# Will this change to a Trainium2 kernel pass its check?

The kernel runs 3 model parts in a row (gemma1b, dsv2, olmo1) on the 8 cores of one Trainium2 chip. It is written with Tile and Bass and kept as a source tree under src/, which a build step joins into one file. The check builds it, runs it in the instruction-level simulator with the race detector on, and compares the outputs with a reference. The source before the change passes.

## The change

~~~diff
--- a/src/dsv2/mlp.py
+++ b/src/dsv2/mlp.py
@@ -50,10 +50,11 @@
     e = k.banks.free[bank] = act_copy(k, out, y) if n % 2 else copy(k.dve, out, y)
     k.m["d_y part", g, n] = e
     if g and quad:
-        k.m["d_y", g, i] = [k.exchange.scatter(dst[:, :, i, :], src[:, :, i, :], "R p S c -> S p R c", after=[k.m["d_y part", g, n - 1], e])]
+        after = [k.m["d_y part", g, n - 1], e, k.m["y1T"]]
+        k.m["d_y", g, i] = [k.exchange.scatter(dst[:, :, i, :], src[:, :, i, :], "R p S c -> S p R c", after=after)]
 def send_first(k):
     src, dst, word = k.sb["d_y_src0"], k.sb["d_y_dst0"], "R p S i c -> S p R i c"
-    after = [*(k.m["d_y part", 0, n] for n in range(4)), k.m["xg", 1]]
+    after = [*(k.m["d_y part", 0, n] for n in range(4)), k.m["d_mix", 1]]
     sends = [k.exchange.scatter(dst[rows], src[rows], word, after=after) for rows in (slice(0, FIRST), slice(FIRST, 128))]
     k.m["d_y first"], k.m["d_y", 0, 0], k.m["d_y", 0, 1] = sends[0], sends, sends
 def _sums(k, g, bank, tokens, tiles):
--- a/src/dsv2/out.py
+++ b/src/dsv2/out.py
@@ -29,8 +29,7 @@
     dve.wait(t, k.m["gains"])
     by_tile = lambda a: a.rearrange("p (m t) -> p m t", m=2)
     a = k.banks.free[turn_bank] = tt(dve, by_tile(sb["xg_src"][:, g, 0:256]), by_tile(turned), over_tokens(k.g["d_m"], 128), ALU.mult)
-    before = [k.m["y0b", 2]] if g else []
-    k.m["xg", g] = k.exchange.gather(sb[f"xg{g}"].bitcast(I32)[:], sb["xg_src"].bitcast(I32)[:, g, :], "R p c -> S p R c", after=[a, k.m["x2 sums", g], *before])
+    k.m["xg", g] = k.exchange.gather(sb[f"xg{g}"].bitcast(I32)[:], sb["xg_src"].bitcast(I32)[:, g, :], "R p c -> S p R c", after=[a, k.m["x2 sums", g]])
     dve.wait(k.m["x2 sums", g])
     k.m["x2", g] = k.banks.free[bank] = copy(dve, sb["x2"][:, g, :], k.banks.acc(bank, 128, 256))
 def scales(k, g):
--- a/src/dsv2/plan.py
+++ b/src/dsv2/plan.py
@@ -19,8 +19,8 @@
     row("D", 0, ("lat_sq0", [128, 4, 128], BF), ("lat_r0", [128, 128], F32), ("d_prob0", [128, 2, 128], F32), ("d_probn0", [128, 2, 128], BF),
         ("d_probT0", [128, 2, 128], BF), ("d_v", [128, 2, 256], BF), ("d_mix0", [128, 8, 2, 128], BF))
     row("D", 8704, ("lat_sq1", [128, 4, 128], BF), ("lat_r1", [128, 128], F32), ("d_probn1", [128, 2, 256], BF), ("d_probT1", [128, 2, 256], BF))
-    row("D", 13280, ("d_mix1", [128, 8, 2, 128], BF))
-    row("D", 17376, ("xg1", [128, 8, 258], BF))
+    row("D", 13312, ("d_mix1", [128, 8, 2, 128], BF))
+    row("D", 49344, ("xg1", [128, 8, 258], BF))
     row("C", 41088, ("d_prob1", [128, 2, 256], F32))
     row("D", 27136, ("xg0", [128, 8, 258], BF), ("xg_src", [128, 2, 258], BF))
     row("D", 2560, ("x2_sq", [128, 2, 256], BF))
@@ -28,7 +28,6 @@
     row("D", 1024, ("d_a", [128, FF + PAD], BF))
     row("D", 3584, ("y1_tok", [128, 2, 256], BF), *((f"d_hid{g}", [128, 6, EACH], BF) for g in range(GROUPS)), ("x2b", [128, 2, 256], BF))
     row("D", 7680, ("y1f", [48, 256], BF))
-    row("D", 8704, *((f"d_y_src{g}", [128, 8, 2, EACH], BF) for g in range(GROUPS)))
-    for g, place_ in enumerate((21536, 32768)):
-        row("D", place_, (f"d_y_dst{g}", [128, 8, 2, EACH], BF))
+    for name, place_ in (("src0", 12800), ("src1", 17408), ("dst0", 8704), ("dst1", 32768)):
+        row("D", place_, (f"d_y_{name}", [128, 8, 2, EACH], BF))
 
--- a/src/phases/dsv2.py
+++ b/src/phases/dsv2.py
@@ -1,20 +1,20 @@
 from src.common import act_tables
+from src.common.warm import warm
 from src.dsv2 import attend, inputs, lift, mlp, out, project
 from src.gemma1b import finish
 from src.gemma1b import mlp as g_mlp
 from src.phases.mlp import late, late_gelu
 def stream_before(k):
     inputs.load_up(k, "gate", 0, after=[k.m["x1", 2], k.m["y_attn", 1]])
-    inputs.load_up(k, "gate", 4, after=k.m["y", 0].ready)
-    inputs.load_up(k, "gate", 8, 12, after=k.m["y", 1].ready)
+    inputs.load_up(k, "gate", 4, 8, after=k.m["y", 0].ready)
 def stream_behind(k, sent):
     if sent == "kvT":
         inputs.load_tiles(k, "w_o", 0, 16, k.m["kvT", 0].ready)
-        inputs.load_up(k, "up", 0, 4, after=k.m["w parts", 1].read)
-    elif sent == "d_mix":
-        inputs.load_up(k, "up", 8, 12, after=k.m["d_mix", 0].read)
+        inputs.load_up(k, "gate", 12)
+        inputs.load_up(k, "up", 0, 4, 8, after=k.m["w parts", 1].read)
     else:
-        inputs.load_down(k, k.m["xg", 0].read)
+        inputs.load_up(k, "up", 12, after=k.m["xg", 0].read)
+        inputs.load_down(k, ())
 def projections(k, g, banks):
     project.rotary(k, g, banks[0])
     for part, bank in zip((2, 0), banks[1:]):
@@ -35,6 +35,7 @@
     stream_behind(k, "kvT")
     late(k, 5)
     late(k, 6)
+    warm(k, 6, 2)
     lift.latent_squares(k, 0)
     for h, bank in ((0, 6), (1, 7)):
         lift.keys(k, 0, h, bank)
@@ -55,7 +56,6 @@
     project.query(k, 1, 1, banks[3])
     for h in (0, 1):
         attend.mix(k, 0, h, h)
-    stream_behind(k, "d_mix")
     take_projections(k, 1, banks, (7, 2))
     for g in (0, 1):
         finish.spread_rows(k, g)
@@ -63,6 +63,7 @@
     late_gelu(k)
 def second_half(k):
     out.seed(k, 0, 3)
+    warm(k, 8, 0)
     lift.latent_squares(k, 1)
     out.w_o(k, 0, 3)
     out.take(k, 0, 3)
--- a/src/phases/last.py
+++ b/src/phases/last.py
@@ -11,19 +11,18 @@
     mlp.hidden(k, 0, 0)
     for n in range(3):
         inputs.load_keys(k, n, k.m["up done", 2])
+    finish.start(k, 2, 6)
+    mlp.up(k, 0, 1, 0)
+    mlp.turn_hidden(k, 0, 0, True)
     out.w_o(k, 1, 4)
     out.take(k, 1, 4)
-    mlp.up(k, 0, 1, 0, 0, 8)
-    finish.start(k, 2, 6)
-    mlp.up(k, 0, 1, 0, 8)
-    mlp.turn_hidden(k, 0, 0, True)
     finish.late_scale(k, 6)
-    mlp.up(k, 0, 1, 1)
+    mlp.up(k, 0, 1, 1, 0, 4)
+    out.send(k, 1, 4, 5)
+    mlp.up(k, 0, 1, 1, 4)
     mlp.hidden(k, 0, 1)
     stream_for_olmo1(k)
     banks = (6, 7, 4, 5)
-    finish.late_end(k, 7)
-    out.send(k, 1, 4, 5)
     for n in (0, 1):
         mlp.down(k, 0, n, banks[n], (0,))
     mlp.turn_hidden(k, 0, 1, False)
@@ -32,6 +31,7 @@
     for n in range(4):
         mlp.down(k, 0, n, banks[n], (1,))
     mlp.send_first(k)
+    finish.late_end(k, 0)
 def stream_for_olmo1(k):
     for i in range(3):
         inputs.load_projection(k, i, [k.m["rows", "y0_0"], k.m["rows", "y0_1"], k.m["down 1", 2], k.m["seeded", 1]])
~~~

## Review

The change moves tiles in src/dsv2/plan.py, drops or swaps waits in mlp.py and out.py, and reorders both phases. Where do the rows of region D in src/dsv2/plan.py place each tile before the change?

~~~text
$ cat -n src/dsv2/plan.py | sed -n '1,60p'
1	from src.common.kit import BF, F32
2	from src.dsv2.config import EACH, FF, GROUPS, PAD
3	def place(k):
4	    row = k.sb.row
5	    row("C", 0, ("d_wq", [128, 9, 384], BF), ("d_wkv", [128, 9, 192], BF), ("d_lift", [128, 4, 512], BF), ("d_wo", [128, 16, 256], BF),
6	        ("d_down", [128, 6, 2048], BF))
7	    at = row("C", 24704, ("d_wq_raw", [128, 16, 384], BF), ("d_wkv_raw", [128, 16, 192], BF))
8	    assert at <= k.sb.at["d_down"] + 5 * 4096
9	    row("A", 0, ("d_gate", [128, 16 * FF], BF), ("d_up", [128, 16 * FF], BF))
10	    at = row("D", 43712, *((f"yr{h}", [128, 8, 11, 16], BF) for h in (0, 1)),
11	             *((f"kvT{h}", [128, 512], BF) for h in (0, 1)), *((f"kv_src{h}", [128, 64], BF) for h in (0, 1)),
12	             *((f"k_raw{h}", [128, 128], BF) for h in (0, 1)))
13	    at = row("D", at, ("qn", [128, 2, 256], BF), ("q_raw", [128, 256], BF), ("q_rot", [128, 256], BF), ("d_t1", [128, 128], F32),
14	        ("d_t2", [128, 128], F32), ("d_cosT", [128, 256], BF), ("d_sinT", [128, 256], BF), ("d_mix_src", [128, 2, 128], BF),
15	        ("k_rot", [128, 256], BF), ("kn", [128, 2, 256], BF), ("fold", [128, 384], F32))
16	    assert k.sb.at["fold"] == 58304 and at <= 60096
17	    row("D", 56768, ("fold2", [128, 384], F32))
18	    row("D", 60096, ("x2", [128, 2, 256], F32))
19	    row("D", 0, ("lat_sq0", [128, 4, 128], BF), ("lat_r0", [128, 128], F32), ("d_prob0", [128, 2, 128], F32), ("d_probn0", [128, 2, 128], BF),
20	        ("d_probT0", [128, 2, 128], BF), ("d_v", [128, 2, 256], BF), ("d_mix0", [128, 8, 2, 128], BF))
21	    row("D", 8704, ("lat_sq1", [128, 4, 128], BF), ("lat_r1", [128, 128], F32), ("d_probn1", [128, 2, 256], BF), ("d_probT1", [128, 2, 256], BF))
22	    row("D", 13280, ("d_mix1", [128, 8, 2, 128], BF))
23	    row("D", 17376, ("xg1", [128, 8, 258], BF))
24	    row("C", 41088, ("d_prob1", [128, 2, 256], F32))
25	    row("D", 27136, ("xg0", [128, 8, 258], BF), ("xg_src", [128, 2, 258], BF))
26	    row("D", 2560, ("x2_sq", [128, 2, 256], BF))
27	    row("D", 42176, ("d_th", [128, 384], F32))
28	    row("D", 1024, ("d_a", [128, FF + PAD], BF))
29	    row("D", 3584, ("y1_tok", [128, 2, 256], BF), *((f"d_hid{g}", [128, 6, EACH], BF) for g in range(GROUPS)), ("x2b", [128, 2, 256], BF))
30	    row("D", 7680, ("y1f", [48, 256], BF))
31	    row("D", 8704, *((f"d_y_src{g}", [128, 8, 2, EACH], BF) for g in range(GROUPS)))
32	    for g, place_ in enumerate((21536, 32768)):
33	        row("D", place_, (f"d_y_dst{g}", [128, 8, 2, EACH], BF))
~~~

Region D held d_mix1 at 13280 and xg1 at 17376. Hazards opened: new neighbours of xg1, d_mix1 and the d_y tiles, lost y0b wait. Who reads and writes them in dsv2/mlp.py?

~~~text
$ cat -n src/dsv2/mlp.py | sed -n '1,80p'
1	from src.common.kit import ACT, ALU
2	from src.common.ops import act_copy, activate, copy, mm, stt, tt, turn
3	from src.dsv2.config import FF, PAD, PARTS
4	BANKS = ((0, 2), (1, 3))
5	FIRST = 48
6	def pad_hidden(k):
7	    k.pool.wait(k.m["d_prob", 0, 0], k.m["d_prob", 0, 1])
8	    k.m["d_zeros"] = k.pool.done(k.nc.gpsimd.memset(k.sb["d_a"][:, FF : FF + PAD], 0.0))
9	def up(k, g, part, which, k0=0, k1=16):
10	    sb, w, bank, (h0, n) = k.sb, ("d_gate", "d_up")[which], BANKS[part][which], PARTS[part]
11	    k.pe.wait(k.m[w], k.m["xg", g], k.banks.free[bank] if k0 == 0 else None)
12	    for kt in range(k0, k1):
13	        t = mm(k, k.banks.acc(bank, 128, n), sb[f"xg{g}"][:, kt // 2, 128 * (kt % 2) : 128 * (kt % 2) + 128],
14	               sb[w][:, FF * kt + h0 : FF * kt + h0 + n], kt == 0, kt == 15, mark=kt == k1 - 1)
15	    k.m["d_up", g, part, which] = t
16	def hidden(k, g, part):
17	    sb, (gate, up_), (h0, n) = k.sb, BANKS[part], PARTS[part]
18	    a, th = sb["d_a"][:, h0 : h0 + n], sb["d_th"][:, 0:n]
19	    k.act.wait(k.m["d_up", g, part, 0], k.m["x2_half", g], k.m.get("d_th free"))
20	    t = activate(k, th, k.banks.acc(gate, 128, n), ACT.Tanh, scale=sb[f"x2_half{g}"][:])
21	    k.dve.wait(t, k.m["turned", 0, part] if g else None)
22	    s = k.banks.free[gate] = k.m["d_th free"] = stt(k.dve, a, th, 1.0, k.banks.acc(gate, 128, n), ALU.add, ALU.mult)
23	    k.dve.wait(s, k.m["d_up", g, part, 1], k.m["x2_square", g])
24	    k.m["d_hid rows", g, part] = k.banks.free[up_] = stt(k.dve, a, k.banks.acc(up_, 128, n), sb[f"x2_square{g}"][:], a, ALU.mult, ALU.mult)
25	def turn_hidden(k, g, part, on_act):
26	    sb, bank = k.sb, BANKS[part][0]
27	    k.pe.wait(k.m["d_hid rows", g, part], k.m["d_zeros"], k.banks.free[bank])
28	    for j in range(3):
29	        at = 128 * (3 * part + j)
30	        t = turn(k, k.banks.turn(bank, 128, 128, 128 * j), sb["d_a"][:, at : at + 128], k.c["ident"], mark=j == 2)
31	    k.m["turned", g, part] = t
32	    out, src = sb[f"d_hid{g}"][:, 3 * part : 3 * part + 3, :], k.banks.turn(bank, 128, 384).rearrange("p (j t) -> p j t", j=3)
33	    lane = k.act if on_act else k.dve
34	    lane.wait(t)
35	    k.m["d_hid", g, part] = k.banks.free[bank] = act_copy(k, out, src) if on_act else copy(k.dve, out, src)
36	def down(k, g, n, bank, parts=(0, 1)):
37	    sb, (i, quad) = k.sb, divmod(n, 2)
38	    y = k.banks.acc(bank, 128, 512).rearrange("p (s c) -> p s c", s=4)
39	    k.pe.wait(k.m["d_down"], k.banks.free[bank] if parts[0] == 0 else None)
40	    for part in parts:
41	        k.pe.wait(k.m["d_hid", g, part])
42	        for j in range(3 * part, 3 * part + 3):
43	            w = sb["d_down"][:, j, :].rearrange("p (s i c) -> p i s c", s=8, i=2)[:, i, 4 * quad : 4 * quad + 4, :]
44	            t = mm(k, y, sb[f"d_hid{g}"][:, j, :], w, j == 0, j == 5, mark=j == 3 * part + 2)
45	    if parts[-1] == 0:
46	        return
47	    src, dst = sb[f"d_y_src{g}"], sb[f"d_y_dst{g}"]
48	    lane, out = (k.dve, k.act)[n % 2], src[:, 4 * quad : 4 * quad + 4, i, :]
49	    lane.wait(t)
50	    e = k.banks.free[bank] = act_copy(k, out, y) if n % 2 else copy(k.dve, out, y)
51	    k.m["d_y part", g, n] = e
52	    if g and quad:
53	        k.m["d_y", g, i] = [k.exchange.scatter(dst[:, :, i, :], src[:, :, i, :], "R p S c -> S p R c", after=[k.m["d_y part", g, n - 1], e])]
54	def send_first(k):
55	    src, dst, word = k.sb["d_y_src0"], k.sb["d_y_dst0"], "R p S i c -> S p R i c"
56	    after = [*(k.m["d_y part", 0, n] for n in range(4)), k.m["xg", 1]]
57	    sends = [k.exchange.scatter(dst[rows], src[rows], word, after=after) for rows in (slice(0, FIRST), slice(FIRST, 128))]
58	    k.m["d_y first"], k.m["d_y", 0, 0], k.m["d_y", 0, 1] = sends[0], sends, sends
59	def _sums(k, g, bank, tokens, tiles):
60	    count = tiles[-1] + 1 - tiles[0]
61	    y = k.banks.acc(bank, tokens, 128 * count)
62	    for r in range(8):
63	        t = mm(k, y, k.c["ident"][0:tokens, 0:tokens], k.sb[f"d_y_dst{g}"][0:tokens, r, tiles[0] : tiles[-1] + 1, :], r == 0, r == 7, mark=r == 7)
64	    return y, t
65	def first_rows(k, bank, turn_bank):
66	    sb = k.sb
67	    k.pe.wait(k.m["d_y first"], k.banks.free[bank])
68	    y, t = _sums(k, 0, bank, FIRST, (0, 1))
69	    k.dve.wait(t, k.m["x2", 0])
70	    a = k.banks.free[bank] = tt(k.dve, sb["y1f"][:], y, sb["x2"][0:FIRST, 0, :], ALU.add)
71	    k.pe.wait(a, k.banks.free[turn_bank])
72	    for m in (0, 1):
73	        t = turn(k, k.banks.turn(turn_bank, 128, FIRST, FIRST * m), sb["y1f"][:, 128 * m : 128 * m + 128], k.c["ident"][0:FIRST, 0:FIRST], mark=m == 1)
74	    k.dve.wait(t)
75	    k.m["y1 first"] = k.banks.free[turn_bank] = copy(k.dve, sb["y1_first"][:], k.banks.turn(turn_bank, 128, 2 * FIRST).rearrange("p (m t) -> p m t", m=2))
76	def rows(k, g, bank, tiles=(0, 1)):
77	    sb, cols = k.sb, slice(128 * tiles[0], 128 * tiles[-1] + 128)
78	    k.pe.wait([k.m["d_y", g, i] for i in tiles], k.banks.free[bank])
79	    y, t = _sums(k, g, bank, 128, tiles)
80	    k.dve.wait(t, k.m["x2", g])
~~~

The printed plan placed xg_src after xg0 from 27136 in D. What orders the gather into xg0 and xg1, and what does the removed y0b wait stand between, in dsv2/out.py?

~~~text
$ cat -n src/dsv2/out.py | sed -n '1,47p'
1	import concourse.bass as bass
2	from src.common.kit import ACT, ALU, F32, I32, X
3	from src.common.norms import over_tokens
4	from src.common.ops import activate, copy, mm, stt, ts, tt, turn
5	from src.dsv2.config import EPS, YT
6	def seed(k, g, bank):
7	    sb, x2 = k.sb, k.banks.acc(bank, 128, 256)
8	    k.pe.wait(k.m["y0 side", g], k.m["ones"], k.banks.free[bank])
9	    mm(k, x2, sb["ones"][:], sb["zero"][:].to_broadcast([128, 256]), True, False)
10	    for m in (0, 1):
11	        y = sb[f"y0_side{g}"][:, bass.ds((k.pe_pid * 2 + m) % YT, 1), :].rearrange("p o t -> p (o t)")
12	        k.m["seeded", g] = mm(k, x2[:, 128 * m : 128 * m + 128], y, k.c["ident"], False, False, mark=m == 1)
13	def w_o(k, g, bank):
14	    sb, x2 = k.sb, k.banks.acc(bank, 128, 256)
15	    k.pe.wait(k.m["d_mix", g], k.m["loaded", "d_wo"])
16	    for j in range(16):
17	        k.m["d_out", g] = mm(k, x2, sb[f"d_mix{g}"][:, j // 2, j % 2, :], sb["d_wo"][:, j, :], False, j == 15, mark=j == 15)
18	def take(k, g, bank):
19	    sb, dve, x2 = k.sb, k.dve, k.banks.acc(bank, 128, 256)
20	    dve.wait(k.m["d_out", g])
21	    a = k.m["x2b", g] = copy(dve, sb["x2b"][:, g, :], x2)
22	    k.act.wait(a)
23	    k.m["x2 sums", g] = activate(k, sb["x2_sq"][:, g, :], x2, ACT.Square, accum=sb["xg_src"].bitcast(F32)[:, g, 128:129])
24	def send(k, g, bank, turn_bank):
25	    sb, dve, turned = k.sb, k.dve, k.banks.turn(turn_bank, 128, 256)
26	    k.pe.wait(k.m["x2b", g], k.banks.free[turn_bank])
27	    for m in (0, 1):
28	        t = turn(k, turned[:, 128 * m : 128 * m + 128], sb["x2b"][:, g, 128 * m : 128 * m + 128], k.c["ident"], mark=m == 1)
29	    dve.wait(t, k.m["gains"])
30	    by_tile = lambda a: a.rearrange("p (m t) -> p m t", m=2)
31	    a = k.banks.free[turn_bank] = tt(dve, by_tile(sb["xg_src"][:, g, 0:256]), by_tile(turned), over_tokens(k.g["d_m"], 128), ALU.mult)
32	    before = [k.m["y0b", 2]] if g else []
33	    k.m["xg", g] = k.exchange.gather(sb[f"xg{g}"].bitcast(I32)[:], sb["xg_src"].bitcast(I32)[:, g, :], "R p c -> S p R c", after=[a, k.m["x2 sums", g], *before])
34	    dve.wait(k.m["x2 sums", g])
35	    k.m["x2", g] = k.banks.free[bank] = copy(dve, sb["x2"][:, g, :], k.banks.acc(bank, 128, 256))
36	def scales(k, g):
37	    sb = k.sb
38	    total, half, square = (sb.tiny(f"x2_{n}{g}", [128, 1], F32)[:] for n in ("total", "half", "square"))
39	    k.dve.wait(k.m["xg", g])
40	    parts = sb[f"xg{g}"].bitcast(F32)[:, :, 128:129].rearrange("p r c -> p c r")
41	    a = k.dve.done(k.nc.vector.tensor_reduce(out=total, in_=parts, axis=X, op=ALU.add))
42	    k.dve.wait(a)
43	    a = ts(k.dve, total, total, 4.0 / 2048, ALU.mult, 4 * EPS, ALU.add)
44	    k.pool.wait(a, k.pool.last)
45	    a = k.m["x2_half", g] = tt(k.pool, half, total, sb["minus_half"][:], ALU.pow)
46	    k.dve.wait(a)
47	    k.m["x2_square", g] = stt(k.dve, square, half, 2.0, half, ALU.mult, ALU.mult)
~~~

The printed plan gives places but not the phase order. In what order does src/phases/last.py call finish, mlp.up, out.take and out.send, and with which banks?

~~~text
$ cat -n src/phases/last.py | sed -n '1,80p'
1	from src.common.warm import warm
2	from src.dsv2 import mlp, out
3	from src.gemma1b import finish
4	from src.olmo1 import attend, inputs, project
5	from src.olmo1 import out as o_out
6	from src.phases.keys import turn_keys
7	def first_group(k):
8	    out.scales(k, 0)
9	    mlp.up(k, 0, 0, 0)
10	    mlp.up(k, 0, 0, 1)
11	    mlp.hidden(k, 0, 0)
12	    for n in range(3):
13	        inputs.load_keys(k, n, k.m["up done", 2])
14	    out.w_o(k, 1, 4)
15	    out.take(k, 1, 4)
16	    mlp.up(k, 0, 1, 0, 0, 8)
17	    finish.start(k, 2, 6)
18	    mlp.up(k, 0, 1, 0, 8)
19	    mlp.turn_hidden(k, 0, 0, True)
20	    finish.late_scale(k, 6)
21	    mlp.up(k, 0, 1, 1)
22	    mlp.hidden(k, 0, 1)
23	    stream_for_olmo1(k)
24	    banks = (6, 7, 4, 5)
25	    finish.late_end(k, 7)
26	    out.send(k, 1, 4, 5)
27	    for n in (0, 1):
28	        mlp.down(k, 0, n, banks[n], (0,))
29	    mlp.turn_hidden(k, 0, 1, False)
30	    for n in (2, 3):
31	        mlp.down(k, 0, n, banks[n], (0,))
32	    for n in range(4):
33	        mlp.down(k, 0, n, banks[n], (1,))
34	    mlp.send_first(k)
35	def stream_for_olmo1(k):
36	    for i in range(3):
37	        inputs.load_projection(k, i, [k.m["rows", "y0_0"], k.m["rows", "y0_1"], k.m["down 1", 2], k.m["seeded", 1]])
38	    for part in (0, 1):
39	        inputs.load_values(k, part, [k.m["query", 1, 1], k.m["kn", 1, 1], k.m["d_v", 1]])
40	    for part in (2, 3):
41	        inputs.load_values(k, part, k.m["d_out", 1])
42	def second_group(k):
43	    project.prepare(k)
44	    finish.turn_rows(k, 2, (6, 7))
45	    for part in (4, 5):
46	        inputs.load_values(k, part, k.m["y0 read"])
47	    inputs.load_wo(k, k.m["d_mix", 1].read)
48	    out.scales(k, 1)
49	    mlp.up(k, 1, 0, 0)
50	    mlp.up(k, 1, 0, 1)
51	    mlp.hidden(k, 1, 0)
52	    mlp.first_rows(k, 7, 6)
53	    project.send(k)
54	    mlp.up(k, 1, 1, 0)
55	    mlp.turn_hidden(k, 1, 0, True)
56	    mlp.up(k, 1, 1, 1)
57	    mlp.hidden(k, 1, 1)
58	    turn_keys(k, (4, 5), 0, 1)
59	    mlp.turn_hidden(k, 1, 1, True)
60	    turn_keys(k, (6, 7, 4, 5), 2, 3, 4, 5, 6, 7, 8)
61	    mlp.rows(k, 0, 6)
62	def olmo1(k):
63	    project.center(k, 4)
64	    turn_keys(k, (7, 5), 9, 10, on_act=True)
65	    project.token_scales(k, 4)
66	    mlp.down(k, 1, 0, 0)
67	    project.project(k, 5)
68	    project.spread_scales(k, 4)
69	    mlp.down(k, 1, 1, 1)
70	    project.rotate(k, 4, 5)
71	    turn_keys(k, (7,), 11)
72	    mlp.down(k, 1, 2, 2)
73	    for name in ("y0_0", "y0_1", "y0_2"):
74	        k.finished.output(k.sp, name)
75	    attend.scores(k, 0, 96, 4)
76	    attend.turn_scores(k, 4, 5, 6)
77	    attend.softmax(k, 5, 6)
78	    mlp.down(k, 1, 3, 3)
79	    attend.turn_probs(k, 5, 6)
80	    attend.mix(k, 0, 4)
~~~

The printed plan covers the dsv2 tiles of D but not those of other models. Which other rows place tiles in region D, and at what offsets?

~~~text
$ grep -rnE 'row\(|\.at\[|EACH =|^(EACH|FF|PAD|FIRST|GROUPS)' src
src/olmo1/plan.py:4:    row("B", 0, ("o_kT", [128, 96, 128], BF), ("o_w", [128, 3, 16, 256], BF))
src/olmo1/plan.py:5:    at = row("C", 0, ("o_v0", [128, 64, 128], BF), ("o_c", [128, 16, 48], BF), ("o_sq", [128, 16, 48], BF), ("o_mix", [128, 8, 2, 48], BF))
src/olmo1/plan.py:7:    row("A", 44160, ("y1T", [128, 8, 2, 48], BF))
src/olmo1/plan.py:8:    row("D", 46016, ("y1_first", [128, 2, 48], BF))
src/olmo1/plan.py:9:    row("D", 36864, ("o_v1", [128, 16, 128], BF))
src/olmo1/plan.py:10:    at = row("D", 46272, ("o_v2", [128, 16, 128], BF), ("o_wo", [128, 16, 256], BF))
src/olmo1/plan.py:12:    at = row("D", 27168, ("o_e", [96, 128], F32), ("o_p", [96, 128], BF), ("o_pT", [128, 96], BF), ("o_qk", [128, 4, 48], BF),
src/olmo1/plan.py:15:    row("D", 25632, ("o_cg", [128, 16, 48], BF))
src/olmo1/plan.py:16:    row("D", 31232, ("o_s", [128, 96], F32))
src/gemma1b/config.py:8:PAD = 128 * 7 - FF
src/gemma1b/config.py:10:GROUPS, EACH = 3, 16
src/gemma1b/inputs.py:20:def _by_row(k, name):
src/gemma1b/inputs.py:24:    batch.load(*_by_row(k, name))
src/gemma1b/inputs.py:27:    k.m[name] = k.stream.load(*_by_row(k, name), after)
src/gemma1b/plan.py:6:    row("A", 0, ("x_tok", [128, 3, 1152], BF), ("xT", [128, 9, 384], BF), ("w_k", [128, 9, 256], BF), ("w_v", [128, 9, 256], BF),
src/gemma1b/plan.py:9:    row("B", 0, ("w_gate", [128, KT * FF + PAD], BF), ("w_up", [128, KT * FF + PAD], BF), ("w_down", [128, 7, 1152], BF))
src/gemma1b/plan.py:10:    row("B", 24576, *((f"y0_side{g}", [128, KT, 128], BF) for g in (0, 1)))
src/gemma1b/plan.py:11:    row("D", 43712, ("y0_rows0", [128, 1152], BF))
src/gemma1b/plan.py:12:    row("D", 58560, ("y0_rows1", [128, 768], BF))
src/gemma1b/plan.py:13:    row("D", 59840, ("pairs", [128, 64], BF), ("pairs8", [64, 32], BF))
src/gemma1b/plan.py:15:    row("C", 22656, ("junk", [128, 3, 1152], BF), ("x48", [48, 1152], BF))
src/gemma1b/plan.py:16:    at = row("D", 0, ("mask", [128, 2, 384], BF), ("cos", [128, 3, 128], BF), ("sin", [128, 3, 128], BF), ("head_gains", [1, 512], BF),
src/gemma1b/plan.py:21:    at = row("D", at, ("mixT", [128, 2, 192], BF), ("cos_q", [128, 2, 128], BF), ("sin_q", [128, 2, 128], BF))
src/gemma1b/plan.py:23:    at = row("D", 32768, ("xo", [128, KT, OWN], BF), ("x1", [128, KT, OWN], F32), ("nsq", [128, KT, OWN], BF), ("yg", [128, KT, OWN], F32))
src/gemma1b/plan.py:25:        at = row("D", at, (f"h_src{g}", [128, KT, EACH], BF), (f"yr_src{g}", [128, KT + 2, EACH], BF))
src/gemma1b/plan.py:26:    at = row("D", at, ("y0_tok", [16, 1152], BF))
src/gemma1b/plan.py:29:        row("D", BLOCK * g + 4096, (f"y_src{g}", [128, 1152], BF), (f"y_dst{g}", [128, 1152], BF))
src/gemma1b/plan.py:30:    row("D", BLOCK * 2, ("hT2", [128, 8, KT, EACH], BF), ("hid2", [128, 7, 128], BF), ("gate2", [128, 7, 128], BF))
src/gemma1b/plan.py:31:    at = row("D", 43712, *((f"hT{g}", [128, 8, KT, EACH], BF) for g in (0, 1)), *((f"hid{g}", [128, 7, 128], BF) for g in (0, 1)),
src/common/arena.py:18:        self.at[name], self.bytes[name] = at, (start + at, start + at + size)
src/common/arena.py:28:    def row(self, zone, at, *items):
src/dsv2/config.py:6:PAD = 128 * 6 - FF
src/dsv2/config.py:8:GROUPS, EACH = 2, 128
src/dsv2/mlp.py:5:FIRST = 48
src/dsv2/plan.py:5:    row("C", 0, ("d_wq", [128, 9, 384], BF), ("d_wkv", [128, 9, 192], BF), ("d_lift", [128, 4, 512], BF), ("d_wo", [128, 16, 256], BF),
src/dsv2/plan.py:7:    at = row("C", 24704, ("d_wq_raw", [128, 16, 384], BF), ("d_wkv_raw", [128, 16, 192], BF))
src/dsv2/plan.py:8:    assert at <= k.sb.at["d_down"] + 5 * 4096
src/dsv2/plan.py:9:    row("A", 0, ("d_gate", [128, 16 * FF], BF), ("d_up", [128, 16 * FF], BF))
src/dsv2/plan.py:10:    at = row("D", 43712, *((f"yr{h}", [128, 8, 11, 16], BF) for h in (0, 1)),
src/dsv2/plan.py:13:    at = row("D", at, ("qn", [128, 2, 256], BF), ("q_raw", [128, 256], BF), ("q_rot", [128, 256], BF), ("d_t1", [128, 128], F32),
(56 lines in all)
~~~

The listing stopped at 40 of 56 lines; xg1 moves to 49344, where yr of region D ends and kvT begins, and d_y_src0 moves over d_mix1. Does src/common/arena.py check overlap or order accesses by itself?

~~~text
$ cat -n src/common/arena.py | sed -n '1,41p'
1	from concourse import mybir
2	BASE = 16512
3	ZONES = {"CONST": (0, 8192), "A": (8192, 46080), "B": (54272, 49152), "C": (103424, 47232), "D": (150656, 62176)}
4	SIZE = {mybir.dt.bfloat16: 2, mybir.dt.float32: 4}
5	class Arena:
6	    def __init__(self, nc):
7	        self.nc, self.tensors, self.tiny_at = nc, {}, ZONES["CONST"][0]
8	        self.at = {}
9	        self.bytes = {}
10	        self.used = set()
11	        nc.alloc_sbuf_tensor("arena", [128, sum(size for _, size in ZONES.values()) // 2], mybir.dt.bfloat16)
12	    def put(self, name, shape, dtype, zone, at):
13	        size = SIZE[dtype]
14	        for n in shape[1:]:
15	            size *= n
16	        start, room = ZONES[zone]
17	        assert at % 32 == 0 and at + size <= room, (name, zone, at, size, room)
18	        self.at[name], self.bytes[name] = at, (start + at, start + at + size)
19	        self.tensors[name] = self.nc.alloc_sbuf_tensor_at(name, list(shape), dtype, offset=BASE + start + at)
20	        return self.tensors[name]
21	    def tiny(self, name, shape, dtype):
22	        size = SIZE[dtype]
23	        for n in shape[1:]:
24	            size *= n
25	        at, self.tiny_at = self.tiny_at, self.tiny_at + (size + 31) // 32 * 32
26	        self.used.add(name)
27	        return self.put(name, shape, dtype, "CONST", at)
28	    def row(self, zone, at, *items):
29	        for name, shape, dtype in items:
30	            size = SIZE[dtype]
31	            for n in shape[1:]:
32	                size *= n
33	            self.put(name, shape, dtype, zone, at)
34	            at += (size + 31) // 32 * 32
35	        return at
36	    def sharing(self, name):
37	        first, end = self.bytes[name]
38	        return {n for n in self.used if self.bytes[n][0] < end and self.bytes[n][1] > first}
39	    def __getitem__(self, name):
40	        self.used.add(name)
41	        return self.tensors[name]
~~~

The listing showed o_v2 at 46272 followed by o_wo, which the new xg1 at 49344 may share, but not their load waits. What does src/olmo1/inputs.py wait for before each load?

~~~text
$ cat -n src/olmo1/inputs.py | sed -n '1,16p'
1	from src.common.stream import tiles
2	def _slots(cache, first, count):
3	    return cache[first // 2 : (first + count) // 2].rearrange("b h s e -> s (b h) e")
4	def load_keys(k, n, after=(), ahead=None):
5	    rows = k.ins["olmo1_k_past"][16 * n : 16 * n + 16].rearrange("b h s e -> (b h s) e").rearrange("(g p i) e -> p g (i e)", p=128, i=8)
6	    out = k.sb["o_kT"][:, 32 * n : 32 * n + 32, :].rearrange("p (g i) e -> p g (i e)", g=4)
7	    k.m["keys", n] = k.stream.pieces([(out[:, g, :], rows[:, g, :]) for g in range(4)], after, run=1024, ahead=ahead)
8	def load_projection(k, i, after, ahead=None):
9	    w = k.ins[f"olmo1_w_{'qkv'[i]}"]
10	    k.m["o_w", i] = k.stream.pieces([(k.sb["o_w"][:, i, k0 : k0 + 4], tiles(w, k0, k0 + 4)) for k0 in range(0, 16, 4)], after, ahead=ahead)
11	def load_values(k, part, after=(), ahead=None):
12	    out = k.sb["o_v0"][:, 16 * part : 16 * part + 16, :] if part < 4 else k.sb[f"o_v{part - 3}"][:]
13	    src = _slots(k.ins["olmo1_v_past"], 16 * part, 16)
14	    k.m["o_v", part] = k.stream.pieces([(out[:, i : i + 8, :], src[:, i : i + 8, :]) for i in (0, 8)], after, ahead=ahead)
15	def load_wo(k, after):
16	    k.m["o_wo"] = k.stream.load(k.sb["o_wo"][:], tiles(k.ins["olmo1_w_o"], 0, 16), after)
~~~

The diff shows out.send moved ahead of mlp.hidden and late_end moved last. What banks and marks do late_scale, late_end, start and turn_rows use in src/gemma1b/finish.py?

~~~text
$ cat -n src/gemma1b/finish.py | sed -n '1,61p'
1	from src.common.kit import ALU, F32, I32
2	from src.common.norms import over_tiles, pooled_end, pooled_start, squares, token_scale
3	from src.common.ops import act_copy, copy, tt, turn
4	from src.gemma1b.config import D, EACH, KT
5	from src.gemma1b.mlp import total
6	from src.gemma1b.out import norm_end, norm_room, norm_start, own
7	def start(k, g, bank):
8	    y, ready = total(k, g, bank)
9	    k.banks.free[bank] = norm_start(k, g, y, ready, k.g["g_m2"])
10	def y0_of(k, g):
11	    return k.sb[f"yr_src{g}"][:, 0:9, :]
12	def end(k, g, bank):
13	    sb, y = k.sb, y0_of(k, g)
14	    a = norm_end(k, g, bank)
15	    k.dve.wait(a)
16	    sq, yg = norm_room(k, g)
17	    k.m["y0b", g] = tt(k.dve, y, yg, sb["x1"][:, :, own(g)], ALU.add)
18	    k.m["y0 sq", g] = squares(k, y, k.m["y0b", g], sq)
19	def late_scale(k, bank):
20	    k.m["late scale"] = pooled_start(k, norm_room(k, 2)[0], k.m["norm sq", 2], k.sb["n_total"][:], D, bank)
21	def late_end(k, bank):
22	    sb, yg = k.sb, norm_room(k, 2)[1]
23	    scale, t = pooled_end(k, sb["n_total"][:], k.m["late scale"], bank)
24	    k.dve.wait(k.m["norm gained", 2], t)
25	    a = k.banks.free[bank] = tt(k.dve, yg, yg, over_tiles(scale, KT), ALU.mult)
26	    k.dve.wait(a)
27	    k.m["y0b", 2] = tt(k.dve, y0_of(k, 2), yg, sb["x1"][:, :, own(2)], ALU.add)
28	def send(k, g, bank):
29	    sb, src = k.sb, k.sb[f"yr_src{g}"]
30	    ones = [sb["twos"][:] if kt < 7 else sb["ones"][:] for kt in range(KT)]
31	    ready = [k.m["y0 sq", g], k.m["twos"]]
32	    scale = src.bitcast(F32)[:].rearrange("p a b -> p (a b)")[:, 72:88]
33	    a = token_scale(k, norm_room(k, g)[0], ready, scale, 2048, bank, ones)
34	    k.m["yr", g] = k.exchange.gather(sb[f"yr{g}"].bitcast(I32)[:].rearrange("p r a b -> p r (a b)"), src.bitcast(I32)[:].rearrange("p a b -> p (a b)"),
35	                                      "R p f -> S p R f", after=[a, k.m["y0b", g]])
36	def _turn(k, n, src, outs, banks):
37	    done = []
38	    for b, k0, k1, out in ((banks[0], 0, 6, outs[0]), (banks[1], 6, 9, outs[1])):
39	        k.pe.wait(k.banks.free[b])
40	        for kt in range(k0, k1):
41	            t = turn(k, k.banks.turn(b, n, 128, 128 * (kt - k0)), src[:, kt, :], k.c["ident"], mark=kt == k1 - 1)
42	        k.act.wait(t)
43	        e = k.banks.free[b] = act_copy(k, out, k.banks.turn(b, n, 128 * (k1 - k0)))
44	        done.append(e)
45	    return done
46	def spread_rows(k, g):
47	    k.pool.wait(k.m["yr", g], k.m["up done", 2], k.pool.last)
48	    out = k.sb[f"y0_side{g}"][:].rearrange("p k (r t) -> p r k t", r=8)
49	    k.m["y0 side", g] = copy(k.pool, out, k.sb[f"yr{g}"][:, :, 0:9, :])
50	def turn_all_rows(k, g, banks):
51	    sb = k.sb
52	    k.pe.wait(k.m["y0 side", g])
53	    k.act.wait(k.m["y0 side", g], k.m["k_rot", 1], k.m["q_rot", 1])
54	    outs = (sb["y0_rows1"][:], sb["y0_rows2"][:]) if g else (sb["y0_rows0"][:, 0:768], sb["y0_rows0"][:, 768:1152])
55	    k.m["rows", f"y0_{g}"] = _turn(k, 128, sb[f"y0_side{g}"], outs, banks)
56	def turn_rows(k, g, banks):
57	    sb = k.sb
58	    k.pe.wait(k.m["y0b", g])
59	    done = _turn(k, EACH, y0_of(k, g), (sb["y0_tok"][:, 0:768], sb["y0_tok"][:, 768:1152]), banks)
60	    k.m["rows", "y0_2"] = k.exchange.gather(k.rows["y0_2"][:, :, :], sb["y0_tok"][:], after=done)
61	    k.m["y0 read"] = k.m["rows", "y0_2"].read
~~~

The olmo1 loads go through k.stream. In which queue and order does src/common/stream.py issue them?

~~~text
$ cat -n src/common/stream.py | sed -n '1,22p'
1	from src.common.lanes import Mark
2	def tiles(dram, k0, k1, p=128):
3	    return dram[p * k0 : p * k1, :].rearrange("(k p) c -> p k c", p=p)
4	class Stream:
5	    def __init__(self, k, depth=16):
6	        self.k, self.depth, self.count = k, depth, 0
7	        self.ring = [k.tc.alloc_semaphore(f"stream{i}") for i in range(depth)]
8	        self.issued = []
9	    def load(self, out, in_, after=(), run=None, ahead=None):
10	        sp = self.k.sp
11	        sp.wait(after)
12	        turn, slot = divmod(self.count, self.depth)
13	        self.count += 1
14	        if turn:
15	            sp.wait(Mark(self.ring[slot], 16 * turn))
16	        if ahead:
17	            sp.wait(self.issued[-ahead])
18	        sp.eng.dma_start(out=out, in_=in_, **({"max_dma_last_dim": run} if run else {})).then_inc(self.ring[slot], 16)
19	        self.issued.append(Mark(self.ring[slot], 16 * (turn + 1)))
20	        return self.issued[-1]
21	    def pieces(self, pairs, after=(), run=None, ahead=None):
22	        return [self.load(out, in_, after, run, ahead) for out, in_ in pairs]
~~~

olmo1/inputs.py gates o_wo on the mark passed; the range of xg1, 49344 to 53472, meets o_v2 and o_wo. Who sets y1T, who calls load_wo and load_values, and who reads xg1?

~~~text
$ grep -rnE '"y1T"|load_wo|load_values|o_wo|o_v|"xg"|xg\{|xg1|"y0 read"|y1_first|y1 first' src
src/olmo1/inputs.py:11:def load_values(k, part, after=(), ahead=None):
src/olmo1/inputs.py:12:    out = k.sb["o_v0"][:, 16 * part : 16 * part + 16, :] if part < 4 else k.sb[f"o_v{part - 3}"][:]
src/olmo1/inputs.py:14:    k.m["o_v", part] = k.stream.pieces([(out[:, i : i + 8, :], src[:, i : i + 8, :]) for i in (0, 8)], after, ahead=ahead)
src/olmo1/inputs.py:15:def load_wo(k, after):
src/olmo1/inputs.py:16:    k.m["o_wo"] = k.stream.load(k.sb["o_wo"][:], tiles(k.ins["olmo1_w_o"], 0, 16), after)
src/olmo1/project.py:14:    k.m["y1T"] = k.exchange.gather(k.sb["y1T"][:].rearrange("p r m t -> p r (m t)"), k.sb["y1_first"][:].rearrange("p m t -> p (m t)"), "R p f -> S p R f",
src/olmo1/project.py:15:                                     after=[k.m["y1 first"]])
src/olmo1/project.py:17:    sb, y = k.sb, k.sb["y1T"][:].rearrange("p r m t -> p (r m) t")
src/olmo1/project.py:18:    mean, t = column_sums(k, bank, [y[:, j, :] for j in range(16)], sb["over2048"][:], [k.m["y1T"], k.m["over2048"]])
src/olmo1/project.py:19:    k.dve.wait(k.m["y1T"], t)
src/olmo1/project.py:48:    k.m["o_vT"] = k.banks.free[qkv_bank] = tt(dve, sb["o_vT"][:].rearrange("p (h b) -> p h b", h=2), qkv[:, 4:6, :], over_tiles(sb["o_scale"][:], 2), ALU.mult)
src/olmo1/plan.py:5:    at = row("C", 0, ("o_v0", [128, 64, 128], BF), ("o_c", [128, 16, 48], BF), ("o_sq", [128, 16, 48], BF), ("o_mix", [128, 8, 2, 48], BF))
src/olmo1/plan.py:7:    row("A", 44160, ("y1T", [128, 8, 2, 48], BF))
src/olmo1/plan.py:8:    row("D", 46016, ("y1_first", [128, 2, 48], BF))
src/olmo1/plan.py:9:    row("D", 36864, ("o_v1", [128, 16, 128], BF))
src/olmo1/plan.py:10:    at = row("D", 46272, ("o_v2", [128, 16, 128], BF), ("o_wo", [128, 16, 256], BF))
src/olmo1/plan.py:13:             ("o_vT", [128, 96], F32), ("o_q", [128, 96], BF), ("o_qxk", [128, 96], F32))
src/olmo1/attend.py:46:    k.dve.wait(t, k.m["o_vT"], k.m["o_qxk"])
src/olmo1/attend.py:47:    k.m["o_new v"] = k.banks.free[new_bank] = tt(k.dve, sb["o_qxk"][:], sb["o_vT"][:], w, ALU.mult)
src/olmo1/attend.py:51:    k.pe.wait(k.m["o_pT"], [k.m["o_v", i] for i in ((4, 5) if part else range(4))], None if part else k.banks.free[bank])
src/olmo1/attend.py:54:        v = sb["o_v0"][:, s, :] if s < 64 else sb[f"o_v{s // 16 - 3}"][:, s % 16, :]
src/olmo1/out.py:5:    k.pe.wait(k.m["o_mix"], k.m["o_wo"], k.banks.free[bank])
src/olmo1/out.py:7:        t = mm(k, out, sb["o_mix"][:, j // 2, j % 2, :], sb["o_wo"][:, j, :], j == 0, j == 15, mark=j == 15)
src/gemma1b/finish.py:61:    k.m["y0 read"] = k.m["rows", "y0_2"].read
src/phases/last.py:39:        inputs.load_values(k, part, [k.m["query", 1, 1], k.m["kn", 1, 1], k.m["d_v", 1]])
src/phases/last.py:41:        inputs.load_values(k, part, k.m["d_out", 1])
src/phases/last.py:46:        inputs.load_values(k, part, k.m["y0 read"])
src/phases/last.py:47:    inputs.load_wo(k, k.m["d_mix", 1].read)
src/phases/dsv2.py:17:        inputs.load_down(k, k.m["xg", 0].read)
src/phases/dsv2.py:80:    stream_behind(k, "xg")
src/dsv2/mlp.py:11:    k.pe.wait(k.m[w], k.m["xg", g], k.banks.free[bank] if k0 == 0 else None)
src/dsv2/mlp.py:13:        t = mm(k, k.banks.acc(bank, 128, n), sb[f"xg{g}"][:, kt // 2, 128 * (kt % 2) : 128 * (kt % 2) + 128],
src/dsv2/mlp.py:56:    after = [*(k.m["d_y part", 0, n] for n in range(4)), k.m["xg", 1]]
src/dsv2/mlp.py:75:    k.m["y1 first"] = k.banks.free[turn_bank] = copy(k.dve, sb["y1_first"][:], k.banks.turn(turn_bank, 128, 2 * FIRST).rearrange("p (m t) -> p m t", m=2))
src/dsv2/plan.py:23:    row("D", 17376, ("xg1", [128, 8, 258], BF))
src/dsv2/out.py:33:    k.m["xg", g] = k.exchange.gather(sb[f"xg{g}"].bitcast(I32)[:], sb["xg_src"].bitcast(I32)[:, g, :], "R p c -> S p R c", after=[a, k.m["x2 sums", g], *before])
src/dsv2/out.py:39:    k.dve.wait(k.m["xg", g])
src/dsv2/out.py:40:    parts = sb[f"xg{g}"].bitcast(F32)[:, :, 128:129].rearrange("p r c -> p c r")
~~~

The finish.py lines show late_end writing yr_src2 and reading yg and x1; the row that holds x1 and yg starts at 32768, as d_y_dst1 does. What does project.send in src/olmo1/project.py gather into y1T, and after what?

~~~text
$ cat -n src/olmo1/project.py | sed -n '1,55p'
1	from src.common.kit import ALU, BF, F32
2	from src.common.norms import column_sums, over_tiles, over_tokens, pooled_end, pooled_start, squares
3	from src.common.ops import copy, mm, stt, ts, tt
4	def prepare(k):
5	    sb, dve = k.sb, k.dve
6	    temp = sb.tiny("o_rot_t", [128, 128], F32)
7	    dve.wait(k.m["tables"], k.m["gains"])
8	    a = ts(dve, temp[:], k.c["ident"], k.g["cos"], ALU.mult)
9	    dve.wait(a)
10	    k.m["o_rot"] = stt(dve, sb.tiny("o_rot", [128, 128], BF)[:], k.c["swap128"], k.g["sin"], temp[:], ALU.mult, ALU.add)
11	    k.pool.wait(k.pool.last)
12	    k.m["ones_f"] = k.pool.done(k.nc.gpsimd.memset(sb.tiny("ones_f", [128, 1], F32)[:], 1.0))
13	def send(k):
14	    k.m["y1T"] = k.exchange.gather(k.sb["y1T"][:].rearrange("p r m t -> p r (m t)"), k.sb["y1_first"][:].rearrange("p m t -> p (m t)"), "R p f -> S p R f",
15	                                     after=[k.m["y1 first"]])
16	def center(k, bank):
17	    sb, y = k.sb, k.sb["y1T"][:].rearrange("p r m t -> p (r m) t")
18	    mean, t = column_sums(k, bank, [y[:, j, :] for j in range(16)], sb["over2048"][:], [k.m["y1T"], k.m["over2048"]])
19	    k.dve.wait(k.m["y1T"], t)
20	    k.m["o_cg"], k.m["o_sq"] = [], []
21	    for i in (slice(0, 8), slice(8, 16)):
22	        c = k.banks.free[bank] = tt(k.dve, sb["o_c"][:, i, :], y[:, i, :], over_tiles(mean, 8), ALU.subtract)
23	        k.dve.wait(c)
24	        k.m["o_cg"].append(tt(k.dve, sb["o_cg"][:, i, :], sb["o_c"][:, i, :], over_tokens(k.g["o_a"][:, i], 48), ALU.mult))
25	        k.m["o_sq"].append(squares(k, sb["o_c"][:, i, :], c, sb["o_sq"][:, i, :]))
26	def project(k, bank):
27	    out = k.banks.acc(bank, 128, 288).rearrange("p (t b) -> p t b", t=6)
28	    k.pe.wait(k.banks.free[bank], k.m["eps"])
29	    mm(k, k.banks.acc(bank, 128, 288), k.sb["ones"][:], k.sb["zero"][:].to_broadcast([128, 288]), True, False)
30	    for piece in (0, 1):
31	        k.pe.wait(k.m["o_cg"][piece], [k.m["o_w", i][2 * piece : 2 * piece + 2] for i in range(3)])
32	        for part in range(6):
33	            for j in range(8 * piece, 8 * piece + 8):
34	                t = mm(k, out[:, part, :], k.sb["o_w"][:, part // 2, j, 128 * (part % 2) : 128 * (part % 2) + 128], k.sb["o_cg"][:, j, :],
35	                       False, part == 5 and j == 15, mark=j == 15)
36	    k.m["o_qkv"] = t
37	def token_scales(k, bank):
38	    k.m["o_total"] = pooled_start(k, k.sb["o_sq"][:], k.m["o_sq"], k.sb.tiny("o_total", [48, 1], F32)[:], 2048, bank)
39	def spread_scales(k, bank):
40	    scale, t = pooled_end(k, k.sb["o_total"][:], k.m["o_total"], bank)
41	    k.dve.wait(t)
42	    k.m["o_scale"] = k.banks.free[bank] = copy(k.dve, k.sb.tiny("o_scale", [128, 48], F32)[:], scale)
43	def rotate(k, bank, qkv_bank):
44	    sb, dve = k.sb, k.dve
45	    qkv = k.banks.acc(qkv_bank, 128, 288).rearrange("p (t b) -> p t b", t=6)
46	    dve.wait(k.m["o_qkv"], k.m["o_scale"])
47	    a = tt(dve, sb["o_qk"][:], qkv[:, 0:4, :], over_tiles(sb["o_scale"][:], 4), ALU.mult)
48	    k.m["o_vT"] = k.banks.free[qkv_bank] = tt(dve, sb["o_vT"][:].rearrange("p (h b) -> p h b", h=2), qkv[:, 4:6, :], over_tiles(sb["o_scale"][:], 2), ALU.mult)
49	    k.pe.wait(a, k.m["o_rot"], k.banks.free[bank])
50	    rot = k.banks.acc(bank, 128, 192)
51	    t = mm(k, rot, sb["o_rot"][:], sb["o_qk"][:].rearrange("p a b -> p (a b)"), True, True, mark=True)
52	    dve.wait(t)
53	    k.m["o_q"] = copy(dve, sb["o_q"][:], rot[:, 0:96])
54	    dve.wait(k.m["o_q"])
55	    k.m["o_qxk"] = k.banks.free[bank] = tt(dve, sb["o_qxk"][:], sb["o_q"][:], rot[:, 96:192], ALU.mult)
~~~

The change uses d_mix 1 as a guard in send_first. What waits do the d_mix gather and the probT turns have in src/dsv2/attend.py?

~~~text
$ cat -n src/dsv2/attend.py | sed -n '1,35p'
1	from src.common.ops import act_copy, copy, mm, turn
2	from src.common.softmax import row_exps, row_probs
3	from src.dsv2.config import SCALE
4	def scores(k, g, h, bank):
5	    sb, rot, keys, q = k.sb, slice(64 * h, 64 * h + 64), 128 * (g + 1), slice(128 * g, 128 * g + 128)
6	    k.pe.wait([(k.m["kn", i, h], k.m["k_rot", i]) for i in range(g + 1)], k.m["query", g, h], k.m["q_rot", g], k.banks.free[bank])
7	    s = k.banks.acc(bank, 128, keys)
8	    mm(k, s, sb["qn"][:, h, q], sb["kn"][:, h, 0:keys], True, False)
9	    mm(k, s, sb["q_rot"][rot, q], sb["k_rot"][rot, 0:keys], False, False)
10	    t = mm(k, s[:, keys - 128 : keys], k.c["ident"], k.c["tri"], False, True, mark=True)
11	    k.m["d_scores", g, h] = (s, t, sb[f"d_prob{g}"][:, h, :], sb[f"d_probn{g}"][:, h, :])
12	def _parts(k, g):
13	    return [k.m["d_scores", g, 0], k.m["d_scores", g, 1]]
14	def exps(k, g, banks):
15	    k.m["d_exps", g] = row_exps(k, f"d{g}", _parts(k, g), SCALE)
16	    for h in (0, 1):
17	        k.banks.free[banks[h]] = k.m["d_exps", g][h]
18	def probs(k, g):
19	    k.m["d_prob", g, 0], k.m["d_prob", g, 1] = row_probs(k, f"d{g}", _parts(k, g), k.m["d_exps", g])
20	def turn_probs(k, g, h, bank):
21	    sb = k.sb
22	    k.pe.wait(k.m["d_prob", g, h], k.banks.free[bank])
23	    for b in range(g + 1):
24	        t = turn(k, k.banks.turn(bank, 128, 128, 128 * b), sb[f"d_probn{g}"][:, h, 128 * b : 128 * b + 128], k.c["ident"], mark=b == g)
25	    k.dve.wait(t)
26	    k.m["d_probT", g, h] = k.banks.free[bank] = copy(k.dve, sb[f"d_probT{g}"][:, h, :], k.banks.turn(bank, 128, 128 * (g + 1)))
27	def mix(k, g, h, bank):
28	    sb, out = k.sb, k.banks.acc(bank, 128, 128)
29	    k.pe.wait(k.m["d_probT", g, h], [k.m["d_v", i] for i in range(g + 1)], k.banks.free[bank])
30	    for b in range(g + 1):
31	        t = mm(k, out, sb["d_v"][:, b, 128 * h : 128 * h + 128], sb[f"d_probT{g}"][:, h, 128 * b : 128 * b + 128], b == 0, b == g, mark=b == g)
32	    k.act.wait(t, k.m["d_mix", 0].read if g else None)
33	    e = k.banks.free[bank] = act_copy(k, sb["d_mix_src"][:, h, :], out)
34	    if h:
35	        k.m["d_mix", g] = k.exchange.gather(sb[f"d_mix{g}"][:], sb["d_mix_src"][:], "R p h t -> S p R h t", after=[e])
~~~

y1T is gathered in second_group before the down calls of group 1. The grep shows load_wo in phases/last.py line 47, guarded by d_mix 1 read. Does the overlap of xg1 with o_v2 and o_wo decide the check?

## Verdict

1. The change moves xg1 to D 49344; its size 8*258*2 = 4128 ends it at 53472. olmo1/plan.py line 10 puts o_v2 at 46272 to 50368 and o_wo at 50368 to 58560, so both meet xg1. The old xg1, 17376 to 21504, met neither.
2. last.py lines 46 and 47 load o_v2 after "y0 read" and o_wo after d_mix 1 read. Stream.load adds waits on its own ring, and arena.py checks no overlap. "y0 read" follows turn_rows, which stands before mlp.up(1) on PE. Nothing makes these loads wait for the xg1 readers, scales(1) and mlp.up(1, ...), or for its arrival. This likely fires and weighs most.
3. d_y_dst1 (32768) meets gemma1b's x1, which late_end reads. The lost y0b wait is replaced by y1T: it follows first_rows, which stands behind late_end on DVE. It is sent before down(1, ...), so no cycle shows.
4. d_y_dst0, 8704 to 12800, meets probT1, ending at 12288; arrival of d_mix 1 follows every core's last mix read. d_y_src0 meets d_mix1, whose w_o reads precede the down matmuls on PE.
5. Other residents of the moved tiles remain open. Likely outcome: a data race on xg1.

Forecast: data race.

## The check

~~~text
tile_stack_gemma1b_dsv2_olmo1.py: 46 modules, 1939 lines
E   concourse.bass_interp.WorkerRaceCondition: Worker process crashed during simulation: 1 (exit code 1), 2 (exit code 1), 3 (exit code 1), 4 (exit code 1), 5 (exit code 1), 6 (exit code 1), 7 (exit code 1), 8 (exit code 1)
E   Worker 1 raised bass_rust.RaceCondition: Multi-core race on timed_kernel/o_v2_228: prior op issued by core 0, current op issued by core 0 (detected on core 0)
E   WRITE(timed_kernel/o_v2_228) without proper synchronization with prior op WRITE(timed_kernel/xg1_203) that updates arrived16 to 2, but this WRITE only waited on arrived16 >= 0. The current op is SDMA packets on HWDGE queue of SP (qSPDynamicHW) engines 0,1,2,3,4,5,6,7,8,9,10,11,12,13,14,15 (#71 on engine 0).
E   Prior Instruction I-2444 :  PL RemoteDMABroadcastHostgenTriggerAnt wait:S[lane_act]>=145 out=[dt.int32@timed_kernel/xg1_203_set:[[1032, 128], [1, 1032]]] in=[dt.int32@timed_kernel/xg_src_206_set+129:[[258, 128], [1, 129]]] contiguous_bytes=516 remote_sem=168 remote_sem_name=arrived16 local_sem_update=SyncUpdate(sync_type='semaphore', id=169, ant_name='read16', update_mode='sem-add-imm', update_value=16, update_reg=None) src_stride_d=0 src_stride_i=262144 src_stride_j=0 dst_stride_s=516 dst_stride_i=262144 dst_stride_j=0 dim_i=128 dim_j=1 dst_shared=False cce=0 cce_dtype=0 replica_group_size=8 port_peer_only=False  layer=timed_kernel
E   Current Instruction I-2600 :  SP DMACopy wait:S[stream7]>=64 out=[dt.bfloat16@timed_kernel/o_v2_228_set+1024:[[2048, 128], [128, 8], [1, 128]]] in=[dt.bfloat16@olmo1_v_past_set+1441792:[[128, 128], [16384, 8], [1, 128]]] queue=qSPDynamicHW mode=Copy oob_is_err=True cce_op=AluOpType.bypass single_packet=False ant_dge_precooked=True  update:S[stream7]+=16 layer=timed_kernel
E   Prior WRITE AP: PhysicalAccessPattern(ap=[[1032, 128], [1, 129]], offset=0, dtype=dt.int32, dynamic_ap_info=None, memref='timed_kernel/xg1_203', memsetref='timed_kernel/xg1_203_set', shape_register=None, bass_ap=None)
E   Current WRITE AP: PhysicalAccessPattern(ap=[[2048, 128], [128, 8], [1, 128]], offset=1024, dtype=dt.bfloat16, dynamic_ap_info=None, memref='timed_kernel/o_v2_228', memsetref='timed_kernel/o_v2_228_set', shape_register=None, bass_ap=None)
E   Shadow view of prior WRITE:1496
E   Shadow view of current WRITE:1603
E   Prior Instruction Traceback:
E     File "test_sim_stack_gemma1b_dsv2_olmo1.py", line 1161, in test_tile_stack_gemma1b_dsv2_olmo1
E       _rtest()
E     File "test_sim_stack_gemma1b_dsv2_olmo1.py", line 867, in test_tile_stack_gemma1b_dsv2_olmo1
E       _ret = tile_stack_gemma1b_dsv2_olmo1_kernel(tc, ins, outs)
E     File "src/main.py:26, in tile_stack_gemma1b_dsv2_olmo1_kernel
E       schedule__run(k)
E     File "src/schedule.py:7, in schedule__run
E       phases_last__dsv2_mlp_and_olmo1(k)
E     File "src/phases/last.py:87, in phases_last__dsv2_mlp_and_olmo1
E       phases_last__first_group(k)
E     File "src/phases/last.py:21, in phases_last__first_group
E       dsv2_out__send(k, 1, 4, 5)
E     File "src/dsv2/out.py:32, in dsv2_out__send
E       k.m["xg", g] = k.exchange.gather(sb[f"xg{g}"].bitcast(common_kit__I32)[:], sb["xg_src"].bitcast(common_kit__I32)[:, g, :], "R p c -> S p R c", after=[a, k.m["x2 sums", g]])
E     File "src/common/exchange.py:26, in gather
E       return self._send(after, out, in_, repeat=word or "R p f -> S R p f")
E     File "src/common/exchange.py:13, in _send
E       trigger = pool.eng.remote_dma_broadcast_einops(out, in_, remote_sem=arrived, local_sem=read, **word)
E     File "concourse/bass.py", line 830, in remote_dma_broadcast_einops
E   Current Instruction Traceback:
E     File "test_sim_stack_gemma1b_dsv2_olmo1.py", line 1161, in test_tile_stack_gemma1b_dsv2_olmo1
E       _rtest()
E     File "test_sim_stack_gemma1b_dsv2_olmo1.py", line 867, in test_tile_stack_gemma1b_dsv2_olmo1
E       _ret = tile_stack_gemma1b_dsv2_olmo1_kernel(tc, ins, outs)
E     File "src/main.py:26, in tile_stack_gemma1b_dsv2_olmo1_kernel
E       schedule__run(k)
E     File "src/schedule.py:7, in schedule__run
E       phases_last__dsv2_mlp_and_olmo1(k)
E     File "src/phases/last.py:88, in phases_last__dsv2_mlp_and_olmo1
...
E     File "src/common/stream.py:18, in load
E       sp.eng.dma_start(out=out, in_=in_, **({"max_dma_last_dim": run} if run else {})).then_inc(self.ring[slot], 16)
E   caused by RuntimeError: in instruction I-2600: OpDebugInfo(OpDebugInfoData { op_name: None, tensorizer_id: None, filename: Some("tile_stack_gemma1b_dsv2_olmo1.py"), lineno: Some(153), bass_funcname: Some("common_stream__Stream.load"), kernel_name: Some("test_tile_stack_gemma1b_dsv2_olmo1:timed_kernel"), 
E   (The other workers' errors are in this exception's `raised`, and on stderr.)
1 failed
~~~

## Finding the cause

The check answered that the overlap decides: the o_v2 load on SP raced with the gather into xg1 over arrived16. Both pieces of o_v2 and the o_wo load were issued in second_group with waits that name neither xg1 nor its readers. Does the run pass when the loads of part 5 and o_wo wait for the last xg1 readers?

The detector names the second piece of o_v2 (element offset 1024, so byte 2048: D 46272 + 2048 = 48320 up to 50368) against the gather into xg1, sent in src/dsv2/out.py. The change of src/dsv2/plan.py from D 17376 to D 49344 puts xg1 at 49344 to 53472, over the end of o_v2 and the start of o_wo (50368). In src/phases/last.py, second_group issues load_values(part 5) after "y0 read" and load_wo after d_mix 1 read; neither covers the arrival of xg1, its matmuls in mlp.up(1, ...) or the reduction in out.scales(1). The old place of xg1 did not meet these tiles. The patch lets the loads of part 5 and o_wo wait for d_up (1, 1, 1) on PE, and for x2_half 1, which follows the DVE reduction.

~~~diff
--- a/src/phases/last.py
+++ b/src/phases/last.py
@@ -42,9 +42,7 @@
 def second_group(k):
     project.prepare(k)
     finish.turn_rows(k, 2, (6, 7))
-    for part in (4, 5):
-        inputs.load_values(k, part, k.m["y0 read"])
-    inputs.load_wo(k, k.m["d_mix", 1].read)
+    inputs.load_values(k, 4, k.m["y0 read"])
     out.scales(k, 1)
     mlp.up(k, 1, 0, 0)
     mlp.up(k, 1, 0, 1)
@@ -54,6 +52,9 @@
     mlp.up(k, 1, 1, 0)
     mlp.turn_hidden(k, 1, 0, True)
     mlp.up(k, 1, 1, 1)
+    xg_read = [k.m["d_up", 1, 1, 1], k.m["x2_half", 1]]
+    inputs.load_values(k, 5, [k.m["y0 read"], *xg_read])
+    inputs.load_wo(k, [k.m["d_mix", 1].read, *xg_read])
     mlp.hidden(k, 1, 1)
     turn_keys(k, (4, 5), 0, 1)
     mlp.turn_hidden(k, 1, 1, True)
~~~

The race between o_v2 and xg1 should be gone, and o_wo should not race with xg1 either, since SP now waits behind every matmul and the reduction that read xg1. The check likely passes; a second hazard of the moved tiles, if any, would show as another race.

~~~text
tile_stack_gemma1b_dsv2_olmo1.py: 46 modules, 1940 lines
Relative error of output 0 in the simulator: 5.175e-03
Relative error of output 1 in the simulator: 6.796e-03
Relative error of output 2 in the simulator: 7.738e-03
1 passed
~~~

The fix was run again with one part left out at a time (lines of the changed kernel):
- src/phases/last.py:45: needed; without it: E   concourse.bass_interp.WorkerRaceCondition: Worker process crashed during simulation: 1 (exit code 1), 2 (exit code 1), 3 (exit code 1), 4 (exit code 1), 5 (exit code 1), 6 (exit code 1), 7 (exit c
- src/phases/last.py:57: needed; without it: E   KeyError: ('o_v', 5)

## Why

The change to src/dsv2/plan.py moved xg1 to D 49344, ending at 53472, across o_v2 (46272 to 50368) and o_wo (50368 to 58560). In src/phases/last.py, second_group loaded o_v2 after "y0 read" and o_wo after the d_mix 1 read mark. The first run raised RaceCondition: the SP write to o_v2 had waited only on arrived16 >= 0, and the prior write to xg1 updates arrived16 to 2. With part 5 and o_wo waiting for d_up (1, 1, 1) and x2_half 1, the check passed; restoring the early loads brought back a WorkerRaceCondition. The runs isolate neither o_wo nor the two added marks from each other. In these versions the early o_v2 load held while xg1 lay on other bytes, raced once they shared bytes, and held there once it waited for xg1's readers.

Read before the verdict: src/dsv2/plan.py:1-60, src/dsv2/mlp.py:1-80, src/dsv2/out.py:1-47, src/phases/last.py:1-80, src/common/arena.py:1-41, src/olmo1/inputs.py:1-16, src/gemma1b/finish.py:1-61, src/common/stream.py:1-22, src/olmo1/project.py:1-55, src/dsv2/attend.py:1-35.
